# Will this change to a Trainium2 kernel pass its check?

The kernel runs 3 model parts in a row (aimv2, helium, llama1b) on the 8 cores of one Trainium2 chip. It is written with Tile and Bass and kept as a source tree under src/, which a build step joins into one file. The check builds it, runs it in the instruction-level simulator with the race detector on, and compares the outputs with a reference. The source before the change passes.

## The change

~~~diff
--- a/src/llama1b/stages.py
+++ b/src/llama1b/stages.py
@@ -14,6 +14,8 @@
 def tables(K):
     with K.section("llama1b_tables") as (nc, A, L, W, R):
         cache.angles(nc, A, L, W)
+def gains(K):
+    with K.section("llama1b_gains") as (nc, A, L, W, R):
         cache.gains(nc, A, L, R)
 def gain(K):
     with K.section("llama1b_gain") as (nc, A, L, W, R):
--- a/src/schedule.py
+++ b/src/schedule.py
@@ -13,91 +13,98 @@
     with K.exchanges():
         aimv2.attention(K)
         aimv2.output(K)
-        aimv2.up(K, 0, ((("q", (6,)),), (("q", (7,)),), (("k", (0, 1)),)), 0, h_loads.raw("v"), h_loads.output(0, 1))
+        with K.joined("first_piece"):
+            aimv2.up(K, 0, ((("q", (6,)),), (("q", (7,)),), (("k", (0, 1)),)), 0, h_loads.raw("v"), h_loads.output(0, 1))
+            aimv2.down(K, "0", folds=(("k", (2, 3)),))
         K.X.settle("mix")
-        aimv2.down(K, "0", folds=(("k", (2, 3)),))
-        aimv2.up(K, 1, ((("k", (4, 5, 6)),), (("k", (7,)), ("v", (0, 1, 2))), ()), 0, h_loads.output(2, 3), l_loads.weights("v"))
-        aimv2.close(K, 0)
-        aimv2.down(K, "10", (0,), (("v", (3,)),))
-        aimv2.factor(K, 0)
-        aimv2.down(K, "10", (1,), (("v", (4, 5)),))
-        aimv2.down(K, "11", folds=(("v", (6, 7)),))
-        helium.touch(K)
+        with K.joined("second_up"):
+            aimv2.up(K, 1, ((("k", (4, 5, 6)),), (("k", (7,)), ("v", (0, 1, 2))), ()), 0, h_loads.output(2, 3), l_loads.weights("v"))
+            aimv2.close(K, 0)
+        with K.joined("second_down"):
+            aimv2.down(K, "10", (0,), (("v", (3,)),))
+            aimv2.factor(K, 0)
+            aimv2.down(K, "10", (1,), (("v", (4, 5)),))
+            aimv2.down(K, "11", folds=(("v", (6, 7)),))
+            helium.touch(K)
         llama.side(K, 1)
-        aimv2.up(K, 2, ((), (), ()), 0, l_loads.weights("q", "k"), chunks=(0, 1))
-        helium.scout(K, aimv2.between)
-        aimv2.close(K, 1)
-        aimv2.down(K, "2", (0,))
-        aimv2.factor(K, 1)
-        aimv2.down(K, "2", (1,))
+        with K.joined("scout"):
+            aimv2.up(K, 2, ((), (), ()), 0, l_loads.weights("q", "k"), chunks=(0, 1))
+            helium.scout(K, aimv2.between)
+        with K.joined("answer"):
+            aimv2.close(K, 1)
+            aimv2.down(K, "2", (0,))
+            aimv2.factor(K, 1)
+            aimv2.down(K, "2", (1,))
+            llama.gains(K)
+            helium.residual(K, (0,))
+            helium.factors(K, 0)
+            helium.product(K, 0, 0)
+            helium.rotate(K, 0, 0)
+            K.warm(3)
         llama.side(K, 0)
         llama.tables(K)
-        helium.residual(K, (0,))
-        helium.factors(K, 0)
-        helium.product(K, 0, 0)
-        helium.rotate(K, 0, 0)
-        K.warm(3)
         helium.answer(K)
-        helium.product(K, 0, 2)
-        helium.rotate(K, 0, 2)
-        K.warm(2)
-        helium.sums(K, 0)
-        helium.factors(K, 1)
-        K.warm(4)
-        helium.scores(K, 0, l_loads.cache("K"))
-        helium.product(K, 1, 0)
-        helium.exponents(K, 0)
-        llama.gain(K)
-        helium.divide(K, 0)
-        helium.rotate(K, 1, 0)
-        aimv2.close(K, 2)
         K.X.settle("parts")
-        for c in range(3):
-            aimv2.gather(K, c)
-        llama.project(K, l_loads.cache("V"), l_loads.output)
-        llama.turn(K)
-        helium.turn_weights(K, 0)
-        aimv2.rows(K)
-        helium.product(K, 1, 2)
-        helium.rotate(K, 1, 2)
-        helium.mix(K, 0)
-        helium.send(K, 0)
-        llama.place(K)
-        helium.sums(K, 1)
-        K.warm(2)
-        helium.scores(K, 1)
-        helium.exponents(K, 1)
-        helium.scores(K, 2)
-        helium.exponents(K, 2)
-        helium.divide(K, 1)
-        llama.keys(K, (0, 1))
-        K.warm(5)
-        helium.turn_weights(K, 1)
-        K.warm(4)
-        helium.divide(K, 2)
-        llama.keys(K, (2, 3))
-        helium.mix(K, 1)
-        helium.send(K, 1)
-        helium.turn_weights(K, 2)
-        llama.keys(K, (4, 5))
-        helium.mix(K, 2)
-        helium.send(K, 2)
+        with K.joined("project"):
+            helium.product(K, 0, 2)
+            helium.rotate(K, 0, 2)
+            K.warm(2)
+            helium.sums(K, 0)
+            helium.factors(K, 1)
+            K.warm(3)
+            helium.scores(K, 0, l_loads.cache("K"))
+            helium.product(K, 1, 0)
+            helium.exponents(K, 0)
+            llama.gain(K)
+            helium.divide(K, 0)
+            helium.rotate(K, 1, 0)
+            aimv2.close(K, 2)
+            for c in range(3):
+                aimv2.gather(K, c)
+            llama.project(K, l_loads.cache("V"), l_loads.output)
+            llama.turn(K)
+            helium.turn_weights(K, 0)
+            aimv2.rows(K)
+            helium.product(K, 1, 2)
+            helium.rotate(K, 1, 2)
+            helium.mix(K, 0)
+            helium.send(K, 0)
+            llama.place(K)
+            helium.sums(K, 1)
+            K.warm(3)
+            helium.scores(K, 1)
+            helium.exponents(K, 1)
+            helium.scores(K, 2)
+            helium.exponents(K, 2)
+            helium.divide(K, 1)
+            llama.keys(K, (0, 1))
+            K.warm(5)
+            helium.turn_weights(K, 1)
+            K.warm(4)
+            helium.divide(K, 2)
+            llama.keys(K, (2, 3))
+            helium.mix(K, 1)
+            helium.send(K, 1)
+            helium.turn_weights(K, 2)
+            llama.keys(K, (4, 5))
+            helium.mix(K, 2)
+            helium.send(K, 2)
+            llama.keys(K, (6, 7))
         aimv2.result(K)
-        llama.keys(K, (6, 7))
-        K.warm(3)
-        llama.scores(K)
-        llama.exponents(K)
-        K.warm(1)
-        helium.residual(K, (1, 2))
-        helium.output(K, 0)
-        llama.divide(K)
-        llama.turn_weights(K)
+        with K.joined("attend"):
+            K.warm(2)
+            llama.scores(K)
+            llama.exponents(K)
+            helium.residual(K, (1, 2))
+            helium.output(K, 0)
+            llama.divide(K)
+            llama.turn_weights(K)
+            K.warm(2)
+            llama.mix(K)
+            K.warm(2)
+            llama.output(K)
         helium.result(K, 0)
         store_block(K, outs, 0, 2)
-        K.warm(2)
-        llama.mix(K)
-        K.warm(2)
-        llama.output(K)
         helium.output(K, 1)
         helium.result(K, 1)
         for i in range(4):
~~~

## Review

The diff wraps many stage calls of src/schedule.py in K.joined, moves llama.gains and helium's first residual, factors, product and rotate calls ahead of llama.side(K, 0) and llama.tables, and shifts K.X.settle("parts"). This look asks where joined, section, warm, settle and exchanges are defined and which files use them.

~~~text
$ grep -rnE 'def (joined|section|warm|settle|exchanges)\b|joined\(|\.settle\(|\.exchanges\(' src
src/schedule.py:13:    with K.exchanges():
src/schedule.py:17:        K.X.settle("mix")
src/schedule.py:54:        K.X.settle("parts")
src/common/kit.py:14:    def exchanges(self):
src/common/kit.py:18:    def warm(self, count, *loads):
src/common/kit.py:28:    def joined(self, name):
src/common/kit.py:42:    def section(self, name):
src/common/lanes.py:36:    def section(self, name):
src/common/exchange.py:23:    def settle(self, group):
src/common/exchange.py:43:                self.settle(group)
src/common/pe.py:11:def warm(nc, A, L, count, width=512):
src/build.py:145:    def joined(self):
src/build.py:196:        out += LOADED[name].joined()
~~~

The grep put joined at src/common/kit.py:28, section at kit.py:42 and lanes.py:36, warm at kit.py:18 and settle at src/common/exchange.py:23. This look asks what K.joined does to the sections called inside it.

~~~text
$ cat -n src/common/kit.py | sed -n '1,70p'
1	from contextlib import contextmanager
2	from concourse.mybir import EngineType as E
3	from src.common import arena, consts, exchange, lanes, pe, ring, stream
4	class Kit:
5	    def __init__(self, tc, ins, tables, received):
6	        self.tc, self.nc, self.ins, self.received = tc, tc.nc, ins, received
7	        self.A = arena.Arena(self.nc)
8	        self.A.plan(*tables)
9	        self.table = self.nc.inline_tensor(consts.table(), "consts")
10	        self.L = lanes.Lanes(tc, 12)
11	        self.W, self.R = stream.Stream(self.nc, self.A, self.L), ring.Ring(self.A, range(7))
12	        self.X, self.pid, self.kept, self.later = None, None, {}, None
13	    @contextmanager
14	    def exchanges(self):
15	        ordered = {E.PE, E.DVE, E.Pool, E.SP}
16	        with self.tc.manual_schedule(engines=ordered), exchange.opened(self.tc, [self.A[n][:] for n in self.received], 30) as self.X:
17	            yield
18	    def warm(self, count, *loads):
19	        with self.section("warm") as (nc, A, L, W, R):
20	            pe.warm(nc, A, L, count)
21	            if loads:
22	                self.start(L, *loads)
23	    def start(self, L, *loads):
24	        L.pe.hold(self.nc.sync, L.pe.n)
25	        for load in loads:
26	            load(self.nc, self.A, self.W, self.ins)
27	    @contextmanager
28	    def joined(self, name):
29	        with self.section(name):
30	            self.L.joined, self.later = True, []
31	            yield
32	            self.L.joined = False
33	        for send in self.later:
34	            send()
35	        self.later = None
36	    def send(self, call):
37	        if self.later is None:
38	            call()
39	        else:
40	            self.later.append(call)
41	    @contextmanager
42	    def section(self, name):
43	        if self.L.joined:
44	            yield self.nc, self.A, self.L, self.W, self.R
45	            return
46	        with self.L.section(name):
47	            self.W.open()
48	            self.R.open()
49	            self.A.ready.clear()
50	            yield self.nc, self.A, self.L, self.W, self.R
~~~

The same grep put a second section at src/common/lanes.py:36, where the memory and engine lanes are likely set. This look asks what a section opens and closes there, and so what a joined section would share or hold for longer.

~~~text
$ cat -n src/common/lanes.py | sed -n '1,60p'
1	from contextlib import contextmanager
2	class Lane:
3	    def __init__(self, home, name):
4	        self.home, self.sem, self.n, self.seen = home, home.tc.alloc_semaphore(name), 0, {}
5	    def up(self, ins, by=1):
6	        ins.then_inc(self.sem, by)
7	        self.n += by
8	        return self.n
9	    def hold(self, engine, n):
10	        if n > self.seen.get(engine.engine, 0):
11	            engine.wait_ge(self.sem, n)
12	            self.seen[engine.engine] = n
13	    def last(self, *tensors):
14	        self.home.done.setdefault((self.sem, self.n), []).extend(t[:] for t in tensors)
15	        for t in tensors:
16	            self.home.marks.setdefault(id(t), {})[self] = self.n
17	class Lanes:
18	    def __init__(self, tc, loads):
19	        self.tc, self.done, self.marks, self.joined = tc, None, {}, False
20	        self.pe, self.act, self.dve, self.pool = (Lane(self, n) for n in ("pe", "act", "dve", "pool"))
21	        self.loads = [Lane(self, f"load{i}") for i in range(loads)]
22	    def engine(self, nc, on):
23	        return (nc.vector, self.dve) if on == "dve" else (nc.scalar, self.act)
24	    def ends(self, A, **names):
25	        for lane, text in names.items():
26	            if text:
27	                getattr(self, lane).last(*(A[name] for name in text.split()))
28	    def after(self, engine, *tensors):
29	        for t in tensors:
30	            for lane, n in self.marks.get(id(t), {}).items():
31	                lane.hold(engine, n)
32	    def uses(self, nc, A, **names):
33	        for name, text in names.items():
34	            self.after({"pe": nc.tensor, "act": nc.scalar, "dve": nc.vector}[name], *(A[tensor] for tensor in text.split()))
35	    @contextmanager
36	    def section(self, name):
37	        lanes = [self.pe, self.act, self.dve, self.pool, *self.loads]
38	        for lane in lanes:
39	            lane.n, lane.seen = 0, {}
40	        self.done, self.marks = {}, {}
41	        with self.tc.tile_critical(name=name, done=self.done):
42	            yield
43	            for lane in lanes:
44	                if lane.n:
45	                    self.done.setdefault((lane.sem, lane.n), [])
46	        self.done = None
~~~

The grep also put settle at src/common/exchange.py:23 and a further call at line 43. This look asks what settle does with the groups mix and parts, and which semaphores it waits on.

~~~text
$ cat -n src/common/exchange.py | sed -n '1,75p'
1	from contextlib import contextmanager
2	from concourse.mybir import EngineType as E
3	from concourse.replica_groups import get_cc_xor_peer_info
4	GROUPS = [list(range(8))]
5	NODE = 128
6	def peer(core, distance):
7	    return get_cc_xor_peer_info(core, distance)
8	def engines(rank):
9	    return bin(peer(rank, rank).peer_dma_mask).count("1")
10	class Exchange:
11	    def __init__(self, tc, handle):
12	        self.tc, self.handle, self.used = tc, handle, 0
13	        self.groups, self.arms = {}, (self.slot(), [])
14	    def slot(self):
15	        self.used += 1
16	        return self.handle.sems[self.used - 1]
17	    def move(self, out, src, group="last", **pattern):
18	        arrived = self.slot()
19	        read, sources = self.groups.get(group) or self.groups.setdefault(group, (self.slot(), []))
20	        inc = self.handle.remote_dma_broadcast_einops(out, src, remote_sem=arrived, local_sem=read, **pattern)
21	        self.handle.wait_inc(arrived, inc, acquire=[out])
22	        sources.append(src)
23	    def settle(self, group):
24	        read, sources = self.groups[group]
25	        self.handle.wait_inc(read, self.tc.nc.gpsimd.remote_dma_broadcast_local_sem_inc * len(sources),
26	                             acquire_for_writing=list(sources), block_collective=True)
27	        sources.clear()
28	    def to_first(self, out, pairs):
29	        arrived, (read, sent) = self.slot(), self.arms
30	        total = sum(engines(r) * len(pairs(r)) for r in range(8))
31	        for arm in self.tc.SwitchCoreId([E.Pool], n=NODE):
32	            rank = arm.logical % 8
33	            to = peer(arm.logical, rank)
34	            for dst, src in pairs(rank):
35	                self.handle.remote_dma(dst, src, remote_sem=arrived, local_sem=read, pid=to.peer_pid,
36	                                       routing_id=to.peer_routing_id, dma_engine_mask=to.peer_dma_mask)
37	            if rank == 0:
38	                self.handle.wait_inc(arrived, total, acquire=[out])
39	        sent.append(pairs)
40	    def close(self):
41	        for group, (_, sources) in self.groups.items():
42	            if sources:
43	                self.settle(group)
44	        read, sent = self.arms
45	        for arm in self.tc.SwitchCoreId([E.Pool], n=NODE):
46	            rank = arm.logical % 8
47	            sources = [src for pairs in sent for _, src in pairs(rank)]
48	            self.handle.wait_inc(read, engines(rank) * len(sources), acquire_for_writing=sources, block_collective=True)
49	@contextmanager
50	def opened(tc, outs, count):
51	    with tc.collective(replica_groups=GROUPS, shared_outs=outs, sems=count) as handle:
52	        exchange = Exchange(tc, handle)
53	        yield exchange
54	        exchange.close()
~~~

K.joined opens one section, makes later sections yield without reset, and defers every K.send until the section ends; settle waits on a group's local semaphore. Kit line 11 names stream.Stream and ring.Ring, opened once per section. This look asks what the stream holds, and where.

~~~text
$ grep -rnE '.*' src/common/stream.py
1:class Stream:
2:    def __init__(self, nc, A, lanes):
3:        self.nc, self.A, self.lanes = nc, A, lanes
4:        self.at, self.ticket, self.past, self.sent, self.depth = 0, {}, set(), [], len(lanes.loads)
5:    def open(self):
6:        self.past |= set(self.ticket)
7:        self.ticket, self.sent = {}, []
8:    def load(self, name, src, part=None, key=None, queue=None):
9:        engine = queue or self.nc.sync
10:        lane = self.lanes.loads[self.at % len(self.lanes.loads)]
11:        self.at += 1
12:        if lane.n:
13:            lane.hold(engine, lane.n)
14:        if len(self.sent) >= self.depth:
15:            before, n = self.sent[-self.depth]
16:            before.hold(engine, n)
17:        dst = self.A[name][:] if part is None else part
18:        lane.up(engine.dma_start(out=dst, in_=src), 16)
19:        self.sent.append((lane, lane.n))
20:        self.ticket[key or name] = (lane, lane.n)
21:        lane.last(self.A[name])
22:    def hold(self, engine, *keys):
23:        for key in keys:
24:            assert key in self.ticket or key in self.past, key
25:            if key in self.ticket:
26:                lane, n = self.ticket[key]
27:                lane.hold(engine, n)
~~~

Kit line 48 opens the ring R in a section, and line 11 builds it over range(7). This look asks how the ring hands out its banks, what waits guard the reuse of a bank, and what changes if open comes only once in a joined section.

~~~text
$ grep -rnE '.*' src/common/ring.py
1:class Ring:
2:    def __init__(self, A, banks):
3:        self.A, self.unused, self.credit = A, list(banks), {}
4:    def open(self):
5:        self.credit = {}
6:    def take(self, engine):
7:        bank = self.unused.pop(0)
8:        if bank in self.credit:
9:            lane, n = self.credit.pop(bank)
10:            lane.hold(engine, n)
11:        return bank
12:    def free(self, bank, lane):
13:        if bank in self.unused:
14:            self.unused.remove(bank)
15:        self.unused.append(bank)
16:        self.credit[bank] = (lane, lane.n)
17:        lane.last(self.A.banks[bank])
~~~

Kit lines 36 to 40 queue a send in self.later when a joined section is open, and self.later is None otherwise. This look asks which stages call K.send, X.move or to_first, and which tiles each exchange reads and fills.

~~~text
$ grep -rnE 'K\.send\(|X\.move\(|to_first\(|K\.later|K\.kept|L\.joined|\.ready\b|K\.section\(' src
src/aimv2/stages.py:11:    with K.section("aimv2_attention") as (nc, A, L, W, R):
src/aimv2/stages.py:26:    K.send(lambda: K.X.move(K.A["a_mixS"][:, :, :], K.A["a_mixT"][:, :], "mix", rearrange="R e (S t) -> S e R t", sizes=dict(R=8, S=8, t=64)))
src/aimv2/stages.py:29:    with K.section("helium_twice") as (nc, A, L, W, R):
src/aimv2/stages.py:32:    with K.section("aimv2_output") as (nc, A, L, W, R):
src/aimv2/stages.py:43:        K.send(lambda c=c: K.X.move(K.A[f"a_hmT{c}"][:, :, :, :], K.A[f"a_hm{c}"][:, :, :], repeat="R p k t -> S p R k t"))
src/aimv2/stages.py:44:    with K.section("helium_fold_q") as (nc, A, L, W, R):
src/aimv2/stages.py:51:    with K.section(f"aimv2_up{c}") as (nc, A, L, W, R):
src/aimv2/stages.py:74:    with K.section(f"aimv2_down{name}") as (nc, A, L, W, R):
src/aimv2/stages.py:80:        K.send(lambda: K.X.move(K.A[f"a_rp{name}"][:, :, :, :], K.A[f"a_yp{name}"][:, :, :, :].rearrange("p s k t -> p (s k t)"), "parts",
src/aimv2/stages.py:84:    with K.section(f"aimv2_close{c}") as (nc, A, L, W, R):
src/aimv2/stages.py:91:        K.send(lambda: K.X.move(K.A[f"a_yT{c}"][:, :, :, :], K.A[f"a_y{c}"][:, :, :], repeat="R p k t -> S p R k t"))
src/aimv2/stages.py:93:    with K.section(f"aimv2_factor{c}") as (nc, A, L, W, R):
src/aimv2/stages.py:95:    K.send(lambda: K.X.move(K.A[f"a_yrsA{c}"][:, :, :], K.A[f"a_yrs{c}"][:, :], repeat="R p t -> S p R t"))
src/aimv2/stages.py:97:    with K.section(f"aimv2_gather{c}") as (nc, A, L, W, R):
src/aimv2/stages.py:100:    with K.section("aimv2_rows") as (nc, A, L, W, R):
src/aimv2/stages.py:106:    K.send(lambda: K.X.to_first(y0[:, :, :], pairs))
src/aimv2/attend.py:4:        lane, n = A.ready[part]
src/aimv2/attend.py:28:    L.act.hold(nc.tensor, A.ready["a_v", 1][1])
src/aimv2/qkv.py:22:    A.ready[TO[name], h] = evac.leave(nc, A, L, R, on, held[name], at[name], out, src, scale)
src/common/kit.py:30:            self.L.joined, self.later = True, []
src/common/kit.py:32:            self.L.joined = False
src/common/kit.py:43:        if self.L.joined:
src/common/kit.py:49:            self.A.ready.clear()
src/common/arena.py:11:        self.nc, self.end, self.t, self.ready = nc, BASE, {}, {}
src/common/exchange.py:28:    def to_first(self, out, pairs):
src/llama1b/stages.py:8:    with K.section("llama1b_keys") as (nc, A, L, W, R):
src/llama1b/stages.py:12:    with K.section("llama1b_side") as (nc, A, L, W, R):
src/llama1b/stages.py:15:    with K.section("llama1b_tables") as (nc, A, L, W, R):
src/llama1b/stages.py:19:    with K.section("llama1b_gain") as (nc, A, L, W, R):
src/llama1b/stages.py:22:    with K.section("llama1b_project") as (nc, A, L, W, R):
src/llama1b/stages.py:23:        K.kept["l_qkv"] = projections.run(nc, A, L, R)
src/llama1b/stages.py:26:    with K.section("llama1b_rope") as (nc, A, L, W, R):
src/llama1b/stages.py:27:        rope.turn(nc, A, L, R, K.kept.pop("l_qkv"))
src/llama1b/stages.py:29:    with K.section("llama1b_place") as (nc, A, L, W, R):
src/llama1b/stages.py:32:    with K.section("llama1b_scores") as (nc, A, L, W, R):
src/llama1b/stages.py:33:        K.kept["l_s"] = scoring.run(nc, A, L, R)
src/llama1b/stages.py:35:    with K.section("llama1b_exponents") as (nc, A, L, W, R):
src/llama1b/stages.py:36:        scoring.exponents(nc, A, L, R, *K.kept.pop("l_s"))
src/llama1b/stages.py:38:    with K.section("llama1b_divide") as (nc, A, L, W, R):
src/llama1b/stages.py:41:    with K.section("llama1b_turn") as (nc, A, L, W, R):
(67 lines in all)
~~~

Stream holds a load only on its lane and depth, Ring.take holds on the bank's credit, and the send list shows src/aimv2/stages.py lines 26 to 106; the listing was cut at 40 of 67, so helium sends remain unshown. This look asks what its up, down, close, factor, gather and rows call and send.

~~~text
$ cat -n src/aimv2/stages.py | sed -n '28,107p'
28	    K.warm(2, h_loads.raw("q", (1,)), h_loads.raw("k"), loads.fourth)
29	    with K.section("helium_twice") as (nc, A, L, W, R):
30	        angles.twice(nc, A, L, W)
31	    K.warm(10)
32	    with K.section("aimv2_output") as (nc, A, L, W, R):
33	        n = projection.residual(nc, A, L, W, R)
34	        for ks in config.GROUPS:
35	            s = projection.project(nc, A, L, R, ks, n)
36	        pe.warm(nc, A, L, 1)
37	        n = projection.factor(nc, A, L, R, A["a_sq"], A["a_rs"][:, :], s, 1024, config.EPS)
38	        for c in range(2):
39	            projection.spread(nc, A, L, c, n)
40	        nc.scalar.preload_act_table_set("silu_and_others")
41	        L.ends(A, pe="a_wo a_mixS a_sq ones consts", act="a_xrT a_x1 a_sq a_rs eps", dve="a_xrT a_x1 a_xg a_g a_rs")
42	    for c in range(2):
43	        K.send(lambda c=c: K.X.move(K.A[f"a_hmT{c}"][:, :, :, :], K.A[f"a_hm{c}"][:, :, :], repeat="R p k t -> S p R k t"))
44	    with K.section("helium_fold_q") as (nc, A, L, W, R):
45	        fold.gains(nc, A, L, W)
46	        fold.chunks(nc, A, L, W, "q", range(6))
47	        L.ends(A, dve="h_g2 h_g")
48	        angles.turn(nc, A, L, R)
49	        pe.warm(nc, A, L, 15)
50	def up(K, c, folds, after=0, *more, chunks=range(3)):
51	    with K.section(f"aimv2_up{c}") as (nc, A, L, W, R):
52	        if c == 2:
53	            nc.scalar.preload_act_table_set("silu_and_others")
54	        for m in chunks:
55	            hidden.up(nc, A, L, R, c, m)
56	            for name, ks in folds[m]:
57	                fold.chunks(nc, A, L, W, name, ks)
58	            if m == after and more:
59	                K.start(L, *more)
60	        if c == 1:
61	            nc.scalar.preload_act_table_set(norms.TABLES)
62	def between(nc, A, L, R):
63	    gate, rest = [], []
64	    def first():
65	        gate.append(hidden.silu(nc, A, L, R, 2, 2, *hidden.product(nc, A, L, R, 2, 2, "a_wg")))
66	        nc.scalar.preload_act_table_set(norms.TABLES)
67	    def second():
68	        rest.append(hidden.product(nc, A, L, R, 2, 2, "a_wu"))
69	    def last():
70	        hidden.join(nc, A, L, R, 2, 2, gate[0], *rest[0])
71	    return first, second, last
72	def down(K, name, banks=(0, 1), folds=()):
73	    c, _, count = config.PARTS[name]
74	    with K.section(f"aimv2_down{name}") as (nc, A, L, W, R):
75	        hidden.down(nc, A, L, R, name, banks)
76	        for what, ks in folds:
77	            fold.chunks(nc, A, L, W, what, ks)
78	        L.ends(A, pe=f"a_wd a_hid{c}")
79	    if banks[-1] == 1:
80	        K.send(lambda: K.X.move(K.A[f"a_rp{name}"][:, :, :, :], K.A[f"a_yp{name}"][:, :, :, :].rearrange("p s k t -> p (s k t)"), "parts",
81	                                rearrange="R p (S k t) -> S p R k t", sizes=dict(R=8, S=8, k=count, t=config.PIECES[c][1])))
82	def close(K, c):
83	    names = [name for name, (piece, _, _) in config.PARTS.items() if piece == c]
84	    with K.section(f"aimv2_close{c}") as (nc, A, L, W, R):
85	        for name in names:
86	            at = closing.reduce(nc, A, L, R, name)
87	            if c < 2:
88	                closing.squares(nc, A, L, name, at)
89	        L.ends(A, pe="consts", act=f"a_ysq{c}" if c < 2 else "")
90	    if c < 2:
91	        K.send(lambda: K.X.move(K.A[f"a_yT{c}"][:, :, :, :], K.A[f"a_y{c}"][:, :, :], repeat="R p k t -> S p R k t"))
92	def factor(K, c):
93	    with K.section(f"aimv2_factor{c}") as (nc, A, L, W, R):
94	        closing.factor(nc, A, L, R, c)
95	    K.send(lambda: K.X.move(K.A[f"a_yrsA{c}"][:, :, :], K.A[f"a_yrs{c}"][:, :], repeat="R p t -> S p R t"))
96	def gather(K, c):
97	    with K.section(f"aimv2_gather{c}") as (nc, A, L, W, R):
98	        closing.gather(nc, A, L, c)
99	def rows(K):
100	    with K.section("aimv2_rows") as (nc, A, L, W, R):
101	        closing.rows(nc, A, L, R)
102	def result(K):
103	    y0 = K.A["a_y0A"]
104	    def pairs(r):
105	        return [(y0[16 * r:16 * r + 16, config.rows_of(i) // 128, :], K.A["a_rows"][16 * i:16 * i + 16, :]) for i in range(4)]
106	    K.send(lambda: K.X.to_first(y0[:, :, :], pairs))
~~~

Stages lines 78 to 95 show that moves of a_yp, a_y and a_yrs stand after their sections, so joined blocks delay them; hidden.down now precedes settle("mix"). This look asks where a_mixT, a_yp0, a_hid0 and similar tiles lie and who shares their bytes.

~~~text
$ grep -rnE 'a_mixT|a_yp|a_mixS|a_rp|def plan|a_hid[0{]|l_g[0-9]?\b|"l_(wv|wq|wk|wo|K|V|cos|sin|x0|g_)|h_mix|K\.send|after_load|place\(' src
src/aimv2/stages.py:26:    K.send(lambda: K.X.move(K.A["a_mixS"][:, :, :], K.A["a_mixT"][:, :], "mix", rearrange="R e (S t) -> S e R t", sizes=dict(R=8, S=8, t=64)))
src/aimv2/stages.py:41:        L.ends(A, pe="a_wo a_mixS a_sq ones consts", act="a_xrT a_x1 a_sq a_rs eps", dve="a_xrT a_x1 a_xg a_g a_rs")
src/aimv2/stages.py:43:        K.send(lambda c=c: K.X.move(K.A[f"a_hmT{c}"][:, :, :, :], K.A[f"a_hm{c}"][:, :, :], repeat="R p k t -> S p R k t"))
src/aimv2/stages.py:78:        L.ends(A, pe=f"a_wd a_hid{c}")
src/aimv2/stages.py:80:        K.send(lambda: K.X.move(K.A[f"a_rp{name}"][:, :, :, :], K.A[f"a_yp{name}"][:, :, :, :].rearrange("p s k t -> p (s k t)"), "parts",
src/aimv2/stages.py:91:        K.send(lambda: K.X.move(K.A[f"a_yT{c}"][:, :, :, :], K.A[f"a_y{c}"][:, :, :], repeat="R p k t -> S p R k t"))
src/aimv2/stages.py:95:    K.send(lambda: K.X.move(K.A[f"a_yrsA{c}"][:, :, :], K.A[f"a_yrs{c}"][:, :], repeat="R p t -> S p R t"))
src/aimv2/stages.py:106:    K.send(lambda: K.X.to_first(y0[:, :, :], pairs))
src/aimv2/output.py:16:        last = pe.group(nc, out[:, k * 64:(k + 1) * 64], ((A["a_wo"][:, h, ks.start + k::8], A["a_mixS"][:, h, :]) for h in range(8)))
src/aimv2/mlp.py:24:    L.dve.up(nc.vector.tensor_tensor(out=A[f"a_hid{c}"][0:w, m, :], in0=A[f"a_sil{c}"][0:w, m, :], in1=A.f32(bank)[0:w, 0:n], op=ALU.mult))
src/aimv2/mlp.py:26:    L.ends(A, dve=f"a_hid{c} a_sil{c}")
src/aimv2/mlp.py:34:    L.uses(nc, A, pe=f"a_hid{c}")
src/aimv2/mlp.py:39:                            ((A["a_wd"][0:f, m, first + j * n + i::8], A[f"a_hid{c}"][0:f, m, :]) for m, (_, f) in enumerate(config.F_CHUNKS)))
src/aimv2/mlp.py:41:        out = A[f"a_yp{name}"][:, :, j * n:(j + 1) * n, :].rearrange("p s c t -> p c s t")
src/aimv2/mlp.py:43:        L.ends(A, **{"dve" if j % 2 else "act": f"a_yp{name}"})
src/aimv2/close.py:12:    n = L.pe.up(pe.group(nc, out, ((consts.get(A, "ident"), A[f"a_rp{name}"][:, r, :, :]) for r in range(8))))
src/aimv2/close.py:13:    L.pe.last(A[f"a_rp{name}"])
src/aimv2/front.py:50:    L.dve.last(A["a_mixT"])
src/aimv2/plan.py:10:    ("a_mixT", (128, 512), BF), ("a_mixS", (128, 8, 64), BF),
src/aimv2/plan.py:16:        (f"a_sil{_c}", (128, 3, 8 * _w), BF), (f"a_hid{_c}", (128, 3, 8 * _w), BF),
src/aimv2/plan.py:25:    TENSORS += [(f"a_yp{_n}", (128, 8, _k, config.PIECES[_c][1]), BF), (f"a_rp{_n}", (128, 8, _k, config.PIECES[_c][1]), BF)]
src/aimv2/plan.py:27:RECEIVED = ("a_mixS", "a_hmT0", "a_hmT1", "a_rp0", "a_rp10", "a_rp11", "a_rp2", "a_yT0", "a_yT1", "a_yrsA0", "a_yrsA1", "a_y0A")
src/aimv2/attend.py:33:    out = A["a_mixT"][:, :].rearrange("p (s i t) -> p i s t", s=8, i=4)[:, 2 * h:2 * h + 2, :, :]
src/schedule.py:65:        llama.place(K)
src/common/arena.py:13:    def place(self, name, shape, dtype=BF):
src/common/arena.py:18:    def plan(self, *tables):
src/common/arena.py:25:                    self.place(name, *todo.pop(name))
src/common/arena.py:29:            self.place(name, shape, dtype)
src/common/layout.py:2:    (("a_x", "a_hs", "a_hT", "a_wq", "a_wk", "a_wv", "a_qT", "a_kT", "a_v", "a_mixT"),
src/common/layout.py:3:     ("a_sil0", "a_sil1", "a_sil2", "a_hid0", "a_hid1", "a_hid2", "l_V", "l_wq", "l_wk", "l_wv", "l_wkv")),
src/common/layout.py:4:    (("a_p",), ("a_yp0", "a_yp2"), ("a_rows",)),
src/common/layout.py:5:    (("a_pT",), ("a_yp10", "a_yp11"), ("a_ya",)),
src/common/layout.py:6:    (("a_wo",), ("l_KT", "l_wo")),
src/common/layout.py:9:    (("l_K0", "l_K1"), ("h_pT1", "h_pT2", "l_p")),
src/build.py:20:    return SRC.parent / (module.replace(".", "/") + ".py")
src/build.py:47:        self.prefix = "" if name == "src.main" else name.removeprefix("src.").replace(".", "_") + "__"
src/build.py:181:    def place(name):
src/build.py:186:                place(x)
src/build.py:191:            place(name)
src/build.py:195:        where.append((len(out), name.replace(".", "/") + ".py"))
(86 lines in all)
~~~

Layout lines 2 to 9 put a_mixT with l_V and l_wv, a_yp0 with a_rows, a_yp10 with a_ya, and l_K0 with h_pT1 and l_p. Settled: down writes a_yp, not a_mixT's row. This look asks which tiles llama.gains, side and the l_loads functions read and write.

~~~text
$ grep -rnE 'cache\.(gains|angles|side|gain)|def (gains|angles|side|gain|cache|weights|output|keys)\b|l_g[a-z0-9_]*|l_side|l_K[01{]|l_ang|l_freq|l_norm|W\.(load|hold)' src/llama1b
src/llama1b/stages.py:7:def keys(K, which):
src/llama1b/stages.py:11:def side(K, c):
src/llama1b/stages.py:13:        cache.side(nc, A, L, c)
src/llama1b/stages.py:16:        cache.angles(nc, A, L, W)
src/llama1b/stages.py:17:        cache.gains(nc, A, L, R)
src/llama1b/stages.py:18:def gain(K):
src/llama1b/stages.py:46:def output(K):
src/llama1b/project.py:7:def gain(nc, A, L):
src/llama1b/project.py:9:    gains = A["l_g"][:, :].unsqueeze(2).to_broadcast((128, 16, 16))
src/llama1b/project.py:11:    L.dve.last(A["h_x3A"], A["l_h"], A["l_g"])
src/llama1b/plan.py:5:    ("l_g2", (8, 256), BF), ("l_g", (128, 16), BF), ("l_cs", (16, 2, 32), BF), ("l_cos", (16, 2, 32), F32), ("l_sin", (16, 2, 32), F32),
src/llama1b/plan.py:6:    ("l_K0", (128, 8, 4, 64), BF), ("l_K1", (128, 8, 4, 64), BF), ("l_V", (128, 16, 4, 64), BF),
src/llama1b/cache.py:6:def angles(nc, A, L, W):
src/llama1b/cache.py:7:    W.hold(nc.gpsimd, ("l_cs", 0), ("l_cs", 1))
src/llama1b/cache.py:12:def side(nc, A, L, c):
src/llama1b/cache.py:16:def gains(nc, A, L, R):
src/llama1b/cache.py:19:    n = L.pe.up(pe.turn(nc, [out[:, c * 8:(c + 1) * 8] for c in range(2)], [A["l_g2"][:, c::2] for c in range(2)], consts.get(A, "ident", 8)[:, 0:8]))
src/llama1b/cache.py:20:    evac.leave(nc, A, L, R, "act", bank, n, A["l_g"][:, :].rearrange("q (r n) -> q n r", n=2), out.rearrange("q (n r) -> q n r", n=2))
src/llama1b/cache.py:21:    L.ends(A, pe="l_g2 consts", act="l_g")
src/llama1b/cache.py:23:    W.hold(nc.tensor, ("l_K", a // 2))
src/llama1b/cache.py:24:    bank, on, raw = R.take(nc.tensor), "dve" if a in (0, 3, 5, 6) else "act", f"l_K{a // 4}"
src/llama1b/loads.py:2:    W.load("l_g2", ins["llama1b_g_a"][:].rearrange("(r m) -> r m", r=8))
src/llama1b/loads.py:4:        W.load("l_cs", ins[name][0:1, :].to_broadcast((16, 32)), part=A["l_cs"][:, c, :], key=("l_cs", c))
src/llama1b/loads.py:5:def cache(which):
src/llama1b/loads.py:9:            name, at = (f"l_K{c // 2}", 4 * (c % 2)) if which == "K" else ("l_V", 4 * c)
src/llama1b/loads.py:10:            W.load(name, src[:, 4 * c:4 * c + 4, :, :], part=A[name][:, at:at + 4, :, :], key=("l_" + which, c))
src/llama1b/loads.py:12:def weights(*names):
src/llama1b/loads.py:19:                W.load("l_w" + name, w[:, r:r + step, :], part=out[:, r:r + step, :], key=("l_w" + name, r))
src/llama1b/loads.py:21:def output(nc, A, W, ins):
src/llama1b/loads.py:26:            W.load("l_wo", w[:, a, cols], part=A["l_wo"][:, a, cols], key=("l_wo", a, c))
~~~

Cache lines 16 to 21 show gains reading l_g2, consts and no tile of side; l_K0 keeps chunks 0 and 1, so h_pT1 may follow keys. Open: waits between stages that lost a section boundary. This look asks which reads carry L.uses or L.after in the whole of src.

~~~text
$ grep -rnE 'L\.uses\(|L\.after\(|lanes\.(uses|after)\(|h_pT[0-9{]|h_mixT?[0-9{]' src
src/aimv2/mlp.py:34:    L.uses(nc, A, pe=f"a_hid{c}")
src/aimv2/close.py:25:    L.uses(nc, A, pe=f"a_ysq{c}")
src/aimv2/close.py:34:    L.uses(nc, A, act=f"a_y{c}")
src/aimv2/close.py:39:    L.uses(nc, A, pe="a_ya")
src/common/layout.py:9:    (("l_K0", "l_K1"), ("h_pT1", "h_pT2", "l_p")),
src/common/layout.py:10:    (("a_wg", "a_wu", "a_wd"), ("l_qk", "l_v", "h_rs1", "h_csr1", "h_x21", "h_x22", "h_pT0")),
src/llama1b/mix.py:3:    L.uses(nc, A, pe="l_p")
src/llama1b/mix.py:8:    L.uses(nc, A, pe="l_pT l_vx l_dg")
src/llama1b/output.py:3:    L.uses(nc, A, pe="l_M")
src/llama1b/project.py:18:    L.uses(nc, A, pe="l_h")
src/llama1b/project.py:22:    L.uses(nc, A, pe="l_s16")
src/llama1b/rope.py:6:    L.after(nc.vector, A.banks[bank], A["l_rs"])
src/llama1b/rope.py:20:    L.uses(nc, A, pe="l_qk l_v")
src/llama1b/scores.py:8:    L.uses(nc, A, pe="l_Q l_kn l_KT")
src/llama1b/scores.py:16:    L.after(nc.vector, A.banks[new], A.banks[old])
src/llama1b/scores.py:30:    L.uses(nc, A, dve="l_stat l_p")
src/helium/stages.py:41:        L.ends(A, pe=f"h_p{i} consts", act=f"h_pT{i}", dve=f"h_pT{i}" if i == 2 else "")
src/helium/stages.py:45:        L.ends(A, pe=f"h_v h_pT{i}")
src/helium/stages.py:47:    K.send(lambda: K.X.move(K.A[f"h_mixA{i}"][:, :, :, :], K.A[f"h_mix{i}"][:, :, :], repeat="R p h t -> S p R h t"))
src/helium/output.py:18:    L.uses(nc, A, dve="h_x20")
src/helium/output.py:25:    L.uses(nc, A, pe=f"h_x2{i}")
src/helium/rope.py:24:    L.after(nc.vector, A.banks[bank], A[f"h_csr{part}"], A[f"h_rs{part}"])
src/helium/rope.py:31:    L.uses(nc, A, pe=f"h_qc{part}")
src/helium/plan.py:17:    TENSORS += [(f"h_stat{_i}", (128, 3, 2), F32), (f"h_p{_i}", (128, 2, _n), BF), (f"h_pT{_i}", (128, _i + 1, 2, 128), BF),
src/helium/plan.py:18:                (f"h_x2{_i}", (128, 2, 128), BF), (f"h_mix{_i}", (128, 2, 128), BF), (f"h_mixA{_i}", (128, 8, 2, 128), BF),
src/helium/attend.py:4:    L.uses(nc, A, pe="h_qr")
src/helium/attend.py:18:        L.after(nc.vector, A.banks[bank])
src/helium/attend.py:25:    L.uses(nc, A, dve=f"h_p{i} h_stat{i}")
src/helium/attend.py:30:    m, out = 2 * (i + 1), A[f"h_pT{i}"][:, :, :, :].rearrange("p j h t -> p (j h t)")
src/helium/attend.py:31:    L.uses(nc, A, pe=f"h_p{i}", act="l_K0", dve="l_K0")
src/helium/attend.py:37:    L.uses(nc, A, pe=f"h_v h_pT{i}")
src/helium/attend.py:40:    n = L.pe.up(pe.group(nc, out, ((A["h_v"][:, j, :], A[f"h_pT{i}"][:, j, :, :]) for j in range(i + 1))))
src/helium/attend.py:41:    lane, _ = evac.leave(nc, A, L, R, "dve" if i == 2 else "act", bank, n, A[f"h_mix{i}"][:, :, :], out)
src/helium/attend.py:42:    lane.last(A[f"h_mix{i}"])
src/helium/qkv.py:29:    L.uses(nc, A, pe=f"h_vb{part}")
~~~

The lines show guards on h_pT, h_p, l_K0 and many others, and layout line 10 puts h_rs1 and h_pT0 on a_wd's row; they did not show every reader. This look asks, in the file that grep printed, how scout, answer, residual, factors, rotate, sums and send mark, load or send tiles.

~~~text
$ cat -n src/helium/stages.py | sed -n '1,70p'
1	from src.helium import attend as attention
2	from src.helium import output as projection
3	from src.helium import qkv
4	from src.helium import scout as scouting
5	def scout(K, between):
6	    with K.section("helium_scout") as (nc, A, L, W, R):
7	        scouting.run(nc, A, L, R, *between(nc, A, L, R))
8	    K.send(lambda: K.X.move(K.A["h_scoutA"][:, :, :, :], K.A["h_scout"][:, :, :], repeat="R p h t -> S p R h t"))
9	def factors(K, p):
10	    with K.section(f"helium_factors{p}") as (nc, A, L, W, R):
11	        qkv.factors(nc, A, L, R, p)
12	def product(K, p, first):
13	    with K.section(f"helium_product{p}{first}") as (nc, A, L, W, R):
14	        K.kept[p, first] = qkv.product(nc, A, L, R, p, first)
15	def rotate(K, p, first):
16	    with K.section(f"helium_rotate{p}{first}") as (nc, A, L, W, R):
17	        qkv.rotate(nc, A, L, R, p, first, K.kept.pop((p, first)))
18	def sums(K, p):
19	    with K.section(f"helium_sums{p}") as (nc, A, L, W, R):
20	        qkv.sums(nc, A, L, R, p)
21	def touch(K):
22	    with K.section("helium_touch") as (nc, A, L, W, R):
23	        scouting.touch(nc, A, L)
24	def scores(K, i, *loads):
25	    with K.section(f"helium_scores{i}") as (nc, A, L, W, R):
26	        K.kept["scores", i] = attention.scores(nc, A, L, R, i)
27	        L.ends(A, pe="h_qr consts")
28	        if loads:
29	            K.start(L, *loads)
30	def exponents(K, i):
31	    with K.section(f"helium_exponents{i}") as (nc, A, L, W, R):
32	        attention.exponents(nc, A, L, R, i, K.kept.pop(("scores", i)))
33	        L.ends(A, act=f"h_p{i} h_stat{i}", dve=f"h_stat{i}")
34	def divide(K, i):
35	    with K.section(f"helium_divide{i}") as (nc, A, L, W, R):
36	        attention.divide(nc, A, L, i)
37	        L.ends(A, dve=f"h_p{i} h_stat{i}")
38	def turn_weights(K, i):
39	    with K.section(f"helium_turn{i}") as (nc, A, L, W, R):
40	        attention.turn(nc, A, L, R, i)
41	        L.ends(A, pe=f"h_p{i} consts", act=f"h_pT{i}", dve=f"h_pT{i}" if i == 2 else "")
42	def mix(K, i):
43	    with K.section(f"helium_mix{i}") as (nc, A, L, W, R):
44	        attention.mix(nc, A, L, R, i)
45	        L.ends(A, pe=f"h_v h_pT{i}")
46	def send(K, i):
47	    K.send(lambda: K.X.move(K.A[f"h_mixA{i}"][:, :, :, :], K.A[f"h_mix{i}"][:, :, :], repeat="R p h t -> S p R h t"))
48	def residual(K, blocks):
49	    with K.section("helium_residual") as (nc, A, L, W, R):
50	        for i in blocks:
51	            projection.residual(nc, A, L, R, i, "dve" if i else "act")
52	def answer(K):
53	    with K.section("helium_answer") as (nc, A, L, W, R):
54	        projection.scout(nc, A, L, R)
55	    K.send(lambda: K.X.move(K.A["h_x3A"][:, :, :, :], K.A["h_x3"][:, :, :], repeat="R p n t -> S p R n t"))
56	def output(K, i):
57	    with K.section(f"helium_output{i}") as (nc, A, L, W, R):
58	        projection.block(nc, A, L, R, i, "dve" if i else "act")
59	def result(K, i):
60	    y1 = K.A[f"h_y1A{i}"]
61	    K.send(lambda: K.X.to_first(y1[:, :, :], lambda r: [(y1[:, r, :], K.A[f"h_y1{i}"][:, :])]))
~~~

The last lines show answer using projection.scout and sending h_x3, and scores, exponents, divide, turn_weights and mix marking tiles through L.ends; the bodies of residual, factors, rotate and sums were not shown. Among the hazards left open are unread waits inside those bodies. The question now is whether the changed kernel passes the check.

## Verdict

1. The change puts stages in K.joined (kit.py:28-45): lanes, stream and ring reset once, and sends wait for the section's end. Section boundaries ordered stages before; lane holds, bank credits and marks must do so now.
2. Late sends: a_yp0 leaves before close 0, a_yp10 and a_yp11 before close 1, a_yp2 before settle("parts") and close 2. The h_mix sends leave before "attend". No cycle of waits was found.
3. settle("mix") now follows down 0, which writes a_yp0, outside a_mixT's row (layout.py:2-4). settle("parts") precedes "project", whose rows and gather likely write a_rows and a_ya, which share rows with a_yp. Closed for a_mixT, likely for the others.
4. gains before side: cache.py:16-21 reads l_g2 and consts. No load of l_g2 appears in that block. Likely harmless.
5. h_pT1 and h_pT2 lie over l_K0. At 1024 and 1536 bytes they end at 2560; l_K0's chunk 1 begins at 2048. keys (0,1) and (2,3) precede the matching turns, and attend.py:31 holds act and dve on l_K0. Likely closed; the arena's offsets were not read.
6. Products and scores kept in K.kept are taken within the same joined section.
7. Open: waits inside residual, factors, rotate and sums, and rows of layout.py not printed. The guards listed by grep suggest that they hold. This weighs most, and likely comes out safe.

Forecast: passes.

## The check

~~~text
tile_stack_aimv2_helium_llama1b.py: 47 modules, 1637 lines
Relative error of output 0 in the simulator: 3.955e-03
Relative error of output 1 in the simulator: 6.253e-03
Relative error of output 2 in the simulator: 7.592e-03
1 passed
~~~

## What the pass rests on

The check passed with no race reported, so the stage waits held, though the pass does not show which. The grep printed src/aimv2/mlp.py line 34, where down waits for a_hid; first_piece now holds up 0 and down 0 in one section. This look asks whether other waits ahead of down's matrix products also cover a_hid.

~~~text
$ cat -n src/aimv2/mlp.py | sed -n '1,46p'
1	from concourse import mybir
2	from src.aimv2 import config
3	from src.common import evac, pe
4	ALU = mybir.AluOpType
5	ACT = mybir.ActivationFunctionType
6	def product(nc, A, L, R, c, m, name):
7	    (at, w), (first, t), bank = config.F_CHUNKS[m], config.PIECES[c], R.take(nc.tensor)
8	    hT, first = A[f"a_hmT{min(c, 1)}"], first - config.SPREAD[min(c, 1)][0]
9	    out = A.f32(bank)[0:w, 0:8 * t].rearrange("p (r t) -> p r t", r=8)
10	    n = L.pe.up(pe.group(nc, out, ((A[name][:, k, at:at + w], hT[:, :, k, first:first + t]) for k in range(8))))
11	    L.ends(A, pe=f"{name} a_hmT{min(c, 1)}")
12	    return bank, n
13	def silu(nc, A, L, R, c, m, bank, at):
14	    w, n = config.F_CHUNKS[m][1], 8 * config.PIECES[c][1]
15	    L.pe.hold(nc.scalar, at)
16	    s = L.act.up(nc.scalar.activation(out=A[f"a_sil{c}"][0:w, m, :], in_=A.f32(bank)[0:w, 0:n], func=ACT.Silu))
17	    R.free(bank, L.act)
18	    L.act.last(A[f"a_sil{c}"])
19	    return s
20	def join(nc, A, L, R, c, m, s, bank, at):
21	    w, n = config.F_CHUNKS[m][1], 8 * config.PIECES[c][1]
22	    L.pe.hold(nc.vector, at)
23	    L.act.hold(nc.vector, s)
24	    L.dve.up(nc.vector.tensor_tensor(out=A[f"a_hid{c}"][0:w, m, :], in0=A[f"a_sil{c}"][0:w, m, :], in1=A.f32(bank)[0:w, 0:n], op=ALU.mult))
25	    R.free(bank, L.dve)
26	    L.ends(A, dve=f"a_hid{c} a_sil{c}")
27	def up(nc, A, L, R, c, m):
28	    gate, lift = (product(nc, A, L, R, c, m, name) for name in ("a_wg", "a_wu"))
29	    join(nc, A, L, R, c, m, silu(nc, A, L, R, c, m, *gate), *lift)
30	def down(nc, A, L, R, name, banks):
31	    c, first, count = config.PARTS[name]
32	    w = config.PIECES[c][1]
33	    n = 64 // w
34	    L.uses(nc, A, pe=f"a_hid{c}")
35	    for j in banks:
36	        bank = R.take(nc.tensor)
37	        for i in range(n):
38	            last = pe.group(nc, A.f32(bank)[:, i * 8 * w:(i + 1) * 8 * w],
39	                            ((A["a_wd"][0:f, m, first + j * n + i::8], A[f"a_hid{c}"][0:f, m, :]) for m, (_, f) in enumerate(config.F_CHUNKS)))
40	        at = L.pe.up(last)
41	        out = A[f"a_yp{name}"][:, :, j * n:(j + 1) * n, :].rearrange("p s c t -> p c s t")
42	        evac.leave(nc, A, L, R, "dve" if j % 2 else "act", bank, at, out, A.f32(bank).rearrange("p (c s t) -> p c s t", c=n, s=8))
43	        L.ends(A, **{"dve" if j % 2 else "act": f"a_yp{name}"})
~~~

The grep also printed guards in src/helium/attend.py at lines 31 and 37, on h_p, l_K0, h_v and h_pT, whose writers now share the project section. This look asks which of these guards stands without another wait that orders the same reader after the same writer.

~~~text
$ cat -n src/helium/attend.py | sed -n '1,45p'
1	from src.common import consts, evac, pe, softmax
2	def scores(nc, A, L, R, i):
3	    n, tok, out = (i + 1) * 128, slice(i * 128, (i + 1) * 128), []
4	    L.uses(nc, A, pe="h_qr")
5	    for h in range(2):
6	        bank = R.take(nc.tensor)
7	        s = A.f32(bank)
8	        nc.tensor.matmul(s[:, 0:n], A["h_qr"][:, 1 + h, tok], A["h_qr"][:, 0, 0:n], start=True, stop=False)
9	        last = nc.tensor.matmul(s[:, tok], consts.get(A, "ident"), consts.get(A, "mask"), start=False, stop=True)
10	        L.pe.up(last)
11	        L.pe.last(A.banks[bank])
12	        out.append(bank)
13	    return out
14	def exponents(nc, A, L, R, i, banks):
15	    n, st = (i + 1) * 128, A[f"h_stat{i}"]
16	    for h, bank in enumerate(banks):
17	        s = A.f32(bank)[:, 0:n]
18	        L.after(nc.vector, A.banks[bank])
19	        m = softmax.peak(nc, L, s, st[:, 0, h:h + 1])
20	        L.dve.last(A.banks[bank])
21	        softmax.exponents(nc, L, s, A[f"h_p{i}"][:, h, :], st[:, 0, h:h + 1], st[:, 1, h:h + 1], m)
22	        R.free(bank, L.act)
23	def divide(nc, A, L, i):
24	    st = A[f"h_stat{i}"]
25	    L.uses(nc, A, dve=f"h_p{i} h_stat{i}")
26	    softmax.inverse(nc, L, st[:, 1, :], st[:, 2, :])
27	    for h in range(2):
28	        softmax.weigh(nc, L, A[f"h_p{i}"][:, h, :], st[:, 2, h:h + 1])
29	def turn(nc, A, L, R, i):
30	    m, out = 2 * (i + 1), A[f"h_pT{i}"][:, :, :, :].rearrange("p j h t -> p (j h t)")
31	    L.uses(nc, A, pe=f"h_p{i}", act="l_K0", dve="l_K0")
32	    for a in range(0, m, 4):
33	        blocks = range(a, min(a + 4, m))
34	        evac.turned(nc, A, L, R, "dve" if a else "act", [A[f"h_p{i}"][:, c % 2, (c // 2) * 128:(c // 2) * 128 + 128] for c in blocks],
35	                    consts.get(A, "ident"), 128, 128, out[:, a * 128:blocks[-1] * 128 + 128])
36	def mix(nc, A, L, R, i):
37	    L.uses(nc, A, pe=f"h_v h_pT{i}")
38	    bank = R.take(nc.tensor)
39	    out = A.f32(bank)[:, 0:256].rearrange("p (h t) -> p h t", h=2)
40	    n = L.pe.up(pe.group(nc, out, ((A["h_v"][:, j, :], A[f"h_pT{i}"][:, j, :, :]) for j in range(i + 1))))
41	    lane, _ = evac.leave(nc, A, L, R, "dve" if i == 2 else "act", bank, n, A[f"h_mix{i}"][:, :, :], out)
42	    lane.last(A[f"h_mix{i}"])
~~~

The lines of mlp.py show that product takes a bank, join writes a_hid on the vector engine, and line 34 is the only wait in down's printed body that names a_hid, which line 39 reads; attend.py's guards are similar. This run asks what fails in first_piece, where no section boundary stands between up and down, without line 34.

In first_piece, up 0 and down 0 share one section. join (mlp.py:24) writes a_hid0 on the vector engine and down (mlp.py:39) reads it on the tensor engine. A section boundary ordered these two before; line 34 now makes the tensor engine wait for the vector lane's count. Ring.take waits only on a bank's earlier use, and the bank that down takes first is likely the seventh, without credit. Without line 34 the matrix products should read a_hid0 before its last chunk is written.

~~~diff
--- a/src/aimv2/mlp.py
+++ b/src/aimv2/mlp.py
@@ -31,7 +31,6 @@
     c, first, count = config.PARTS[name]
     w = config.PIECES[c][1]
     n = 64 // w
-    L.uses(nc, A, pe=f"a_hid{c}")
     for j in banks:
         bank = R.take(nc.tensor)
         for i in range(n):
~~~

The build should pass; the simulator should then stop at a tensor-engine read of a_hid0 in down 0, as a bad read of bytes unwritten or last written through another tensor, or else as a data race on a_hid0.

~~~text
tile_stack_aimv2_helium_llama1b.py: 47 modules, 1636 lines
E   concourse.bass_interp.WorkerRaceCondition: Worker process crashed during simulation: 1 (exit code 1), 2 (exit code 1), 3 (exit code 1), 4 (exit code 1), 5 (exit code 1), 6 (exit code 1), 7 (exit code 1), 8 (exit code 1)
E   Worker 1 raised bass_rust.RaceCondition: Single-core race (core 0)
E   READ(timed_kernel/a_hid0_107) without proper synchronization with prior op WRITE(timed_kernel/a_hid0_107) which is DVE instruction #51, but this READ is only synchronized with DVE instructions through #35.
E   Prior Instruction I-938 : DVE TensorTensor wait:S[act]>=25 out=[dt.bfloat16@timed_kernel/a_hid0_107_set:[[384, 128], [1, 128]]] in=[dt.bfloat16@timed_kernel/a_sil0_104_set:[[384, 128], [1, 128]], dt.float32@bank4_set:[[512, 128], [1, 128]]] op=AluOpType.mult  update:S[dve]++1 layer=timed_kernel
E   Current Instruction I-998 :  PE Matmult wait:S[act]>=31 out=[dt.float32@bank0_set:[[512, 128], [1, 128]]] in=[dt.bfloat16@timed_kernel/a_hid0_107_set:[[384, 128], [1, 128]], dt.bfloat16@timed_kernel/a_wd_151_set:[[3072, 128], [8, 128]]] start_tensor_calc=True stop_tensor_calc=False tile_size=(128, 128) tile_position=(0, 0)  layer=timed_kernel
E   Prior WRITE AP: PhysicalAccessPattern(ap=[[384, 128], [1, 128]], offset=0, dtype=dt.bfloat16, dynamic_ap_info=None, memref='timed_kernel/a_hid0_107', memsetref='timed_kernel/a_hid0_107_set', shape_register=None, bass_ap=None)
E   Current READ AP: PhysicalAccessPattern(ap=[[384, 128], [1, 128]], offset=0, dtype=dt.bfloat16, dynamic_ap_info=None, memref='timed_kernel/a_hid0_107', memsetref='timed_kernel/a_hid0_107_set', shape_register=None, bass_ap=None)
E   Shadow view of prior WRITE:494
E   Shadow view of current READ:494
E   Prior Instruction Traceback:
E     File "test_sim_stack_aimv2_helium_llama1b.py", line 1161, in test_tile_stack_aimv2_helium_llama1b
E       _rtest()
E     File "test_sim_stack_aimv2_helium_llama1b.py", line 867, in test_tile_stack_aimv2_helium_llama1b
E       _ret = tile_stack_aimv2_helium_llama1b_kernel(tc, ins, outs)
E     File "src/main.py:14, in tile_stack_aimv2_helium_llama1b_kernel
E       schedule__run(tc, ins, outs)
E     File "src/schedule.py:17, in schedule__run
E       aimv2_stages__up(K, 0, ((("q", (6,)),), (("q", (7,)),), (("k", (0, 1)),)), 0, helium_loads__raw("v"), helium_loads__output(0, 1))
E     File "src/aimv2/stages.py:55, in aimv2_stages__up
E       aimv2_mlp__up(nc, A, L, R, c, m)
E     File "src/aimv2/mlp.py:29, in aimv2_mlp__up
E       aimv2_mlp__join(nc, A, L, R, c, m, aimv2_mlp__silu(nc, A, L, R, c, m, *gate), *lift)
E     File "src/aimv2/mlp.py:24, in aimv2_mlp__join
E       L.dve.up(nc.vector.tensor_tensor(out=A[f"a_hid{c}"][0:w, m, :], in0=A[f"a_sil{c}"][0:w, m, :], in1=A.f32(bank)[0:w, 0:n], op=aimv2_mlp__ALU.mult))
E   Current Instruction Traceback:
E     File "test_sim_stack_aimv2_helium_llama1b.py", line 1161, in test_tile_stack_aimv2_helium_llama1b
E       _rtest()
E     File "test_sim_stack_aimv2_helium_llama1b.py", line 867, in test_tile_stack_aimv2_helium_llama1b
E       _ret = tile_stack_aimv2_helium_llama1b_kernel(tc, ins, outs)
E     File "src/main.py:14, in tile_stack_aimv2_helium_llama1b_kernel
E       schedule__run(tc, ins, outs)
E     File "src/schedule.py:18, in schedule__run
E       aimv2_stages__down(K, "0", folds=(("k", (2, 3)),))
E     File "src/aimv2/stages.py:75, in aimv2_stages__down
E       aimv2_mlp__down(nc, A, L, R, name, banks)
E     File "src/aimv2/mlp.py:37, in aimv2_mlp__down
E       last = common_pe__group(nc, A.f32(bank)[:, i * 8 * w:(i + 1) * 8 * w],
E     File "src/common/pe.py:5, in common_pe__group
E       last = nc.tensor.matmul(out, lhsT, rhs, start=n == 0, stop=n == len(pairs) - 1)
E   caused by RuntimeError: in instruction I-998: OpDebugInfo(OpDebugInfoData { op_name: None, tensorizer_id: None, filename: Some("tile_stack_aimv2_helium_llama1b.py"), lineno: Some(86), bass_funcname: Some("common_pe__group"), kernel_name: Some("test_tile_stack_aimv2_helium_llama1b:timed_kernel"), 
E   (The other workers' errors are in this exception's `raised`, and on stderr.)
1 failed
~~~

## Why

In first_piece, K.joined keeps up 0 and down 0 in one section, so lanes.py does not clear the marks between them. join (mlp.py:24-26) writes a_hid0 on the vector engine and marks it on the dve lane; L.uses at mlp.py:34 makes the tensor engine wait for that count. With line 34 removed, the run ended in RaceCondition: PE's read of a_hid0 in down 0 was synchronized with DVE only through #35, while the write was #51. The Matmult's printed wait, for act to reach 31, did not cover that write. The runs do not isolate the other joined sections, the delayed sends or the changed places of settle. In these runs, down 0's read of a_hid0 held with a section boundary or line 34's wait after up 0's write, and failed with neither.

Read before the verdict: src/common/kit.py:1-70, src/common/lanes.py:1-60, src/common/exchange.py:1-75, src/aimv2/stages.py:28-107, src/helium/stages.py:1-70.
